# Will this change to a Trainium2 kernel pass its check?

The kernel runs 3 model parts in a row (beit, dsv2, gptneo) on the 8 cores of one Trainium2 chip. It is written with Tile and Bass and kept as a source tree under src/, which a build step joins into one file. The check builds it, runs it in the instruction-level simulator with the race detector on, and compares the outputs with a reference. The source before the change passes.

## The change

~~~diff
--- a/src/beit/weights.py
+++ b/src/beit/weights.py
@@ -3,6 +3,7 @@
 from src.common.norms import fold_gain
 from src.common.types import ALU
 from src.common.vectors import load
+EARLY = 5
 INTO = ("g_a", "b_a")
 VECS = ("b_o", "ls_a", "g_m", "b_m", "b_down", "ls_m")
 def vec(b, name):
@@ -23,13 +24,13 @@
     for n, name in enumerate(("w_q", "w_k", "w_v")):
         k.nc.sync.dma_start(b.wqkv[:, n], k.ins["beit_" + name][:, :].rearrange("(p j) n -> p j n", j=J))
 def out(k, b):
-    k.stream.load([(b.wo, [(b.wo[:], k.ins["beit_w_o"][:, :].rearrange("(r p) n -> p r n", p=128))])])
+    k.stream.load([(b.wo, [(b.wo[:], k.ins["beit_w_o"][:, :].rearrange("(r p) n -> p r n", p=128))])], depth=EARLY)
 def second(k, b):
     i = k.ins
     k.stream.load([
         (b.wup, [(b.wup[:], i["beit_w_up"][:, :].rearrange("(j p) n -> p j n", p=128))]),
         (b.wdown, [(b.wdown[:], i["beit_w_down"][:, :].rearrange("(m p) n -> p m n", p=128))]),
-    ])
+    ], depth=EARLY)
 def bias(k, b):
     bias = vec(b, "b_a")
     b.bias_ps, b.row_ps = k.arena.ps("mix", [128, 2]), k.arena.ps("gemm", [1, 128])
--- a/src/common/stream.py
+++ b/src/common/stream.py
@@ -1,18 +1,21 @@
-RING = 4
+RING = 5
+PACE = 2
 LIMIT = 2048
 class Stream:
     def __init__(self, k):
-        self.k, self.turn = k, 0
+        self.k, self.count = k, 0
         self.ring = [k.tc.alloc_semaphore(f"stream{i}") for i in range(RING)]
-    def load(self, loads, after=None):
-        tc = self.k.tc
+    def load(self, loads, after=None, depth=PACE):
         for tile, pieces in loads:
-            sem = self.ring[self.turn % RING]
-            self.turn += 1
+            self.count += 1
             pieces = [part for dst, src in pieces for part in split(dst, src)]
-            with tc.tile_critical(name=f"load{self.turn}", done={(sem, 16 * len(pieces)): [tile]}) as section:
-                for dst, src in pieces:
-                    self.k.nc.sync.dma_start(dst, src).then_inc(sem, 16)
+            turns = [self.ring[i % depth] for i in range(len(pieces))]
+            done = {(sem, 16 * turns.count(sem)): [tile] for sem in dict.fromkeys(turns)}
+            with self.k.tc.tile_critical(name=f"load{self.count}", done=done) as section:
+                for i, (dst, src) in enumerate(pieces):
+                    if i >= depth:
+                        self.k.nc.sync.wait_ge(turns[i], 16 * (i // depth))
+                    self.k.nc.sync.dma_start(dst, src).then_inc(turns[i], 16)
             if after:
                 self.k.order.wait(section, after)
 def split(dst, src):
~~~

## Review

The diff rewrites Stream.load so that one load spreads its pieces over several ring semaphores, with waits on the sync queue inside the critical section. Which lines of src/common/stream.py surround that hunk, and how does split cut a piece, so that the number of pieces per load can be counted?

~~~text
$ cat -n src/common/stream.py | sed -n '1,50p'
1	RING = 4
2	LIMIT = 2048
3	class Stream:
4	    def __init__(self, k):
5	        self.k, self.turn = k, 0
6	        self.ring = [k.tc.alloc_semaphore(f"stream{i}") for i in range(RING)]
7	    def load(self, loads, after=None):
8	        tc = self.k.tc
9	        for tile, pieces in loads:
10	            sem = self.ring[self.turn % RING]
11	            self.turn += 1
12	            pieces = [part for dst, src in pieces for part in split(dst, src)]
13	            with tc.tile_critical(name=f"load{self.turn}", done={(sem, 16 * len(pieces)): [tile]}) as section:
14	                for dst, src in pieces:
15	                    self.k.nc.sync.dma_start(dst, src).then_inc(sem, 16)
16	            if after:
17	                self.k.order.wait(section, after)
18	def split(dst, src):
19	    width = 2 * dst.shape[-1]
20	    if len(dst.shape) == 2 or width > LIMIT:
21	        if width <= LIMIT:
22	            return [(dst, src)]
23	        step = LIMIT // 2
24	        cols = [slice(a, min(a + step, dst.shape[-1])) for a in range(0, dst.shape[-1], step)]
25	        if len(dst.shape) == 2:
26	            return [(dst[:, c], src[:, c]) for c in cols]
27	        return [(dst[:, i, c], src[:, i, c]) for i in range(dst.shape[1]) for c in cols]
28	    step, n = max(1, LIMIT // width), dst.shape[1]
29	    return [(dst[:, a:min(a + step, n)], src[:, a:min(a + step, n)]) for a in range(0, n, step)]
~~~

Lines 1-29 show one semaphore per load before the change, rotating over RING = 4, and split cuts a three-dimensional piece into chunks of at most LIMIT = 2048 bytes per partition row. Hazard: with the change, successive loads reuse stream0 onward. Which lines in src/ call stream.load, or touch the ring, wait_ge and order.wait?

~~~text
$ grep -rnE 'stream\.|\bStream\b|order\.wait|wait_ge|tile_critical|\.turn\b|RING' src
src/gptneo/weights.py:11:    k.stream.load([(g.k_past, [(g.k_past[:], rows("k_past"))]), (g.v_past, [(g.v_past[:], rows("v_past"))])], after)
src/gptneo/weights.py:14:    k.stream.load([
src/schedule.py:72:    k.stream.load(d.loads[:count], after)
src/schedule.py:85:        vectors.turn(k, b.turned_vecs, b.vec_rows)
src/schedule.py:89:        vectors.turn(k, d.gains, d.gain_rows)
src/schedule.py:90:        vectors.turn(k, g.vecs, g.vec_rows)
src/schedule.py:218:        gptneo_keys.turn(k, g, range(0, 4))
src/common/section.py:31:        with self.k.tc.tile_critical(name=self.name, done=done) as section:
src/common/section.py:38:                        getattr(nc, engine).wait_ge(sems[other], n)
src/common/stream.py:1:RING = 4
src/common/stream.py:3:class Stream:
src/common/stream.py:5:        self.k, self.turn = k, 0
src/common/stream.py:6:        self.ring = [k.tc.alloc_semaphore(f"stream{i}") for i in range(RING)]
src/common/stream.py:10:            sem = self.ring[self.turn % RING]
src/common/stream.py:11:            self.turn += 1
src/common/stream.py:13:            with tc.tile_critical(name=f"load{self.turn}", done={(sem, 16 * len(pieces)): [tile]}) as section:
src/common/stream.py:17:                self.k.order.wait(section, after)
src/common/machine.py:6:from src.common.stream import Stream
src/common/machine.py:14:        self.stream = Stream(self)
src/common/exchange.py:15:        self.k, self.turn = k, 0
src/common/exchange.py:18:        self.turn ^= 1
src/common/exchange.py:19:        with self.k.tc.collective(replica_groups=GROUPS, shared_outs=list(dsts), sems=len(dsts), stream=f"lane{self.turn}") as cc:
src/beit/weights.py:26:    k.stream.load([(b.wo, [(b.wo[:], k.ins["beit_w_o"][:, :].rearrange("(r p) n -> p r n", p=128))])])
src/beit/weights.py:29:    k.stream.load([
src/dsv2/close.py:27:    k.order.wait(dma, after)
src/dsv2/weights.py:18:    k.stream.load([(d.wkv_raw, [(d.wkv_raw[:], by_group(k.ins["dsv2_w_kv"][:, :]))])])
src/dsv2/weights.py:20:    k.stream.load([(d.wq_raw, [(d.wq_raw[:], by_group(k.ins["dsv2_w_q"][:, :]))])])
src/dsv2/weights.py:22:    k.stream.load([(d.wlift, [(d.wlift[:], by_group(k.ins["dsv2_w_lift"][:, :]))])], after)
src/dsv2/weights.py:24:    k.stream.load([(d.wo2, [(d.wo2[:], k.ins["dsv2_w_o"][:, :].rearrange("(e p) n -> p e n", p=128))])], after)
src/dsv2/weights.py:36:    k.stream.load([(d.wd, [
~~~

The result lists the stream.load callers in gptneo, beit and dsv2 weights and at src/schedule.py:72. Open hazards: a count reached by another load's increments, a clear between loads sharing a semaphore, and an in-section wait that blocks sync. Where do the docs define tile_critical and its done argument?

~~~text
$ grep -rnE 'tile_critical|critical.*(sem|done|clear)|done=' docs
(library or docs, not printed)
~~~

The stream.load callers were listed, among them src/schedule.py:72 with a slice d.loads[:count] and an after argument. What is the order of the loads around src/schedule.py:72, and what after and sync-queue neighbours do they have?

~~~text
$ cat -n src/schedule.py | sed -n '50,115p'
50	    beit_weights.vectors(k, b)
51	    beit_weights.first(k, b)
52	    b.heads()
53	    beit_attention.load_bias(k, b)
54	    k.consts.build()
55	    me = k.nc.gpsimd.partition_id()
56	    beit_qkv.ones(k, b)
57	    beit_weights.out(k, b)
58	    d.tables()
59	    d.raw()
60	    d.attention_weights()
61	    d.moe_weights()
62	    g.vectors()
63	    beit_prologue.load_own(k, b, me)
64	    beit_weights.late_vectors(k, b)
65	    dsv2_weights.vectors(k, d, me)
66	    gptneo_weights.vectors(k, g)
67	    beit_weights.second(k, b)
68	    dsv2_weights.latents(k, d)
69	    dsv2_weights.queries(k, d)
70	    d.loads = dsv2_weights.experts(k, d)
71	def stream_experts(k, d, count, after):
72	    k.stream.load(d.loads[:count], after)
73	    d.loads = d.loads[count:]
74	def beit_heads(k, b, d):
75	    with k.exchange.open(b.mixR[:]) as (mix,):
76	        beit_prologue.run(k, b)
77	        beit_qkv.run(k, b)
78	        dsv2_fold.natural(k, d)
79	        beit_attention.run(k, b)
80	        beit_merge.send(b, mix)
81	def beit_merged(k, b, d, g):
82	    b.middle()
83	    b.boxes()
84	    with k.exchange.open(*(t[:] for t in b.h2R)) as boxes:
85	        vectors.turn(k, b.turned_vecs, b.vec_rows)
86	        beit_prologue.turn_own(k, b)
87	        beit_merge.prepare(k, b)
88	        beit_weights.fold_up(k, b)
89	        vectors.turn(k, d.gains, d.gain_rows)
90	        vectors.turn(k, g.vecs, g.vec_rows)
91	        dsv2_fold.tables(k, d)
92	        for i in range(2):
93	            ps = beit_merge.project(k, b, i)
94	            norm = beit_ffn.norm(k, b, i, boxes[i])
95	            beit_merge.add(k, b, i, ps)
96	            next(norm)
97	            finish(norm)
98	def entry(k, b, d):
99	    b.ffn()
100	    b.close()
101	    d.boxes()
102	    d.entry()
103	    with k.exchange.open(*(t[:] for t in (*b.partR, *d.nR, *d.kvR))) as (p0, p1, n0, n1, kv0, kv1):
104	        beit_close.prepare(k, b)
105	        k.order.landed("h2", b.h2R[0][:])
106	        stream_experts(k, d, 2, after="h2")
107	        dsv2_fold.weights(k, d, False, range(8))
108	        dsv2_fold.weights(k, d, True, range(0, 4))
109	        beit_ffn.up(k, b, 0, before=ACT.Gelu_apprx_tanh)
110	        beit_ffn.down(k, b, 0, range(8), engines=("scalar",))
111	        beit_ffn.send(b, 0, p0)
112	        beit_ffn.up(k, b, 1, after=EXP_LN)
113	        k.order.landed("part", b.partR[0][:])
114	        dsv2_weights.lift(k, d, after="part")
115	        dsv2_enter.residual(d, b.y0T)
~~~

src/schedule.py shows the load order: beit out (line 57), beit second (67), dsv2 latents and queries (68-69), then expert loads after "h2" (106). The grep pointed to programming-models/02-tile.md, lines 118-160, for critical sections and done. What do these lines say about shared semaphores, section entry and in-section waits?

~~~text
$ cat -n docs/trainium-docs/programming-models/02-tile.md | sed -n '112,172p'
(library or docs, not printed)
~~~

For a semaphore listed in done=, the page states that its value on entry is added to the waits in the body, and that an increment made by this core is held until the count of the section before is complete; a tile listed under more than one key needs each of them. Open: how the library enforces this with several semaphores per section. Where in lib/concourse are done's semaphores counted and checked?

~~~text
$ grep -rnE 'done_sem|sems_done|listed (value|sem)|def tile_critical|section_sem|MAX_SEM|max_sem|sem.*(max|limit)' lib/concourse
(library or docs, not printed)
~~~

The same page leaves the tile shapes open, which decide the pieces per load in split. Hazard: a wait count not matching the body's increments, or a tile placed on shared memory. Where are wo, wup, wdown, wkv_raw, wq_raw, wlift and wo2 placed, and who uses them?

~~~text
$ grep -rnE '\b(wo|wup|wdown|wkv_raw|wq_raw|wlift|wo2)\b' src
src/gptneo/close.py:14:        chain(nc, ps[:, m, :], [(g.wo[:, e, m * 128:(m + 1) * 128], g.mix[:, e, :]) for e in range(HEADS)])
src/gptneo/plan.py:12:        self.wo = sb("w_a", 24 * KB, [P, HEADS, N * P], BF, "wo3")
src/gptneo/weights.py:16:        (g.wo, [(g.wo[:], by_group("w_o"))]),
src/beit/merge.py:17:        chain(k.nc, ps[:, j, :], [(b.wo[:, r, j * 128:(j + 1) * 128], b.mixR[:, r, at:at + n]) for r in range(CORES)])
src/beit/plan.py:9:        self.wo = sb("w_a", 6 * KB, [P, CORES, J * P], BF, "wo")
src/beit/plan.py:10:        self.wup = sb("w_a", 22 * KB, [P, J, HID], BF, "wup")
src/beit/plan.py:11:        self.wdown = sb("w_a", 30 * KB, [P, M, J * P], BF, "wdown")
src/beit/weights.py:26:    k.stream.load([(b.wo, [(b.wo[:], k.ins["beit_w_o"][:, :].rearrange("(r p) n -> p r n", p=128))])])
src/beit/weights.py:30:        (b.wup, [(b.wup[:], i["beit_w_up"][:, :].rearrange("(j p) n -> p j n", p=128))]),
src/beit/weights.py:31:        (b.wdown, [(b.wdown[:], i["beit_w_down"][:, :].rearrange("(m p) n -> p m n", p=128))]),
src/beit/weights.py:52:        chain(nc, ps[:, m:m + 1], [(b.wup[:, j, m * 128:(m + 1) * 128], vec(b, "b_m")[:, j:j + 1]) for j in range(J)])
src/beit/weights.py:54:    fold_gain(k, nc.vector, b.wup[:], vec(b, "g_m"), J)
src/beit/ffn.py:20:        full = s.pe([ps[m], b.wup, b.h2R[i]], lambda m=m, v=view: chain(nc, v, [(b.wup[:, j, m * 128:(m + 1) * 128], b.h2R[i][:, :, j, :]) for j in range(J)]))
src/beit/ffn.py:32:            [b.wdown, b.hid[i]], lambda ps, j=j: chain(nc, view(ps), [(b.wdown[:, m, j * 128:(j + 1) * 128], b.hid[i][:, m]) for m in range(M)]),
src/dsv2/merge.py:12:            [d.wo2, d.mix2[i]], lambda ps, m=m: chain(nc, ps[:, 0:SET], [(d.wo2[:, e, m * 128:(m + 1) * 128], d.mix2[i][:, e, :]) for e in range(HEADS)]),
src/dsv2/plan.py:19:        self.wq_raw = sb("w_raw", 0, [P, N, HEADS * QDIM], BF, "wq_raw")
src/dsv2/plan.py:20:        self.wkv_raw = sb("w_raw", 12 * KB, [P, N, L * P + 64], BF, "wkv_raw")
src/dsv2/plan.py:25:        self.wlift = sb("w_att", 0, [P, L, HEADS * (NOPE + VDIM)], BF, "wlift")
src/dsv2/plan.py:26:        self.wo2 = sb("w_att", 4 * KB, [P, HEADS, N * P], BF, "wo2")
src/dsv2/fold.py:6:    raw, eff = (d.wq_raw, d.wq) if query else (d.wkv_raw, d.wkv)
src/dsv2/lift.py:5:    heads = d.wlift[:].rearrange("p l (h c) -> p l h c", h=HEADS)
src/dsv2/lift.py:12:    heads = d.wlift[:].rearrange("p l (h c) -> p l h c", h=HEADS)
src/dsv2/weights.py:18:    k.stream.load([(d.wkv_raw, [(d.wkv_raw[:], by_group(k.ins["dsv2_w_kv"][:, :]))])])
src/dsv2/weights.py:20:    k.stream.load([(d.wq_raw, [(d.wq_raw[:], by_group(k.ins["dsv2_w_q"][:, :]))])])
src/dsv2/weights.py:22:    k.stream.load([(d.wlift, [(d.wlift[:], by_group(k.ins["dsv2_w_lift"][:, :]))])], after)
src/dsv2/weights.py:24:    k.stream.load([(d.wo2, [(d.wo2[:], k.ins["dsv2_w_o"][:, :].rearrange("(e p) n -> p e n", p=128))])], after)
~~~

Neither list showed the counting code; lib/concourse/tile_rust.pyi:849 holds the declaration of tile_critical. The tile shapes came from the plan files. Open: whether that declaration limits waits in the body or several semaphores under one tile. What does its text at lines 849-910 require?

~~~text
$ cat -n lib/concourse/tile_rust.pyi | sed -n '845,915p'
(library or docs, not printed)
~~~

The stream.load grep named k.order.wait at src/common/stream.py:17 and order.landed stands at src/schedule.py:105. Hazard: the sync queue blocking in one load while another waits on it. Which lines define landed and wait, put DMAs on sync, allocate semaphores, or give priorities?

~~~text
$ grep -rnE 'def landed|def wait|add_manual_dep|alloc_semaphore|nc\.sync|"sync"|priority|TileContext|def sb|alloc_sbuf|no_sync_barrier|def load' src
src/common/section.py:43:    return {e: k.tc.alloc_semaphore(f"section_{e}") for e in ENGINES}
src/common/arena.py:27:    def sb(self, region, at, shape, dtype, name, bufs=1):
src/common/stream.py:6:        self.ring = [k.tc.alloc_semaphore(f"stream{i}") for i in range(RING)]
src/common/stream.py:7:    def load(self, loads, after=None):
src/common/stream.py:15:                    self.k.nc.sync.dma_start(dst, src).then_inc(sem, 16)
src/common/order.py:8:    def landed(self, name, ap):
src/common/order.py:13:    def wait(self, inst, name):
src/common/order.py:15:        self.tc.add_manual_dep(inst.ins if isinstance(inst, bass.BassInstruction) else inst, self.marks[name].ins.name, info, reason=f"behind {name}")
src/common/vectors.py:2:def load(k, rows, sources):
src/beit/prologue.py:7:def load(k, b):
src/beit/prologue.py:9:        k.nc.sync.dma_start(b.x[i][:], k.ins["beit_x"][i * 128:(i + 1) * 128, :])
src/beit/prologue.py:10:def load_own(k, b, me):
src/beit/close.py:29:        k.nc.sync.dma_start(k.outs[0][first:first + CORES * n, :].rearrange("(r t) d -> r t d", t=n), boxes[i][:, at:at + n, :])
src/beit/attention.py:8:def load_bias(k, b):
src/beit/attention.py:13:        k.nc.sync.dma_start(b.raw_bias[:, h, :], skewed)
src/beit/weights.py:24:        k.nc.sync.dma_start(b.wqkv[:, n], k.ins["beit_" + name][:, :].rearrange("(p j) n -> p j n", j=J))
src/dsv2/moe_up.py:7:    nc.sync.dma_start(d.grow[:], k.ins["dsv2_gates"][:, :].rearrange("t x -> x t"))
src/dsv2/close.py:26:    dma = k.nc.sync.dma_start(k.outs[1][i * SET:(i + 1) * SET, :], rows[:, :])
src/build.py:158:def load(name):
~~~

The declaration only gives done's type; src/common/order.py:13-15 turns after into a manual dependency of the section on the marked instruction. Sync DMAs stand in beit, dsv2 and close files. Hazard: src/build.py joins the files, so EARLY or PACE could collide. Where else do those names, the region constants, sizes and RING stand?

~~~text
$ grep -rnE '\b(EARLY|PACE|LIMIT|count|HID|QDIM|HEADS|NOPE|VDIM) = |\b(EARLY|PACE)\b|^[A-Z, ]+ = .*[0-9]|namespace|prefix|rename|w_raw|w_att' src
src/gptneo/config.py:2:B, D, HEAD, PAST, EPS = 16, 2048, 128, 128, 1e-5
src/gptneo/config.py:3:HEADS = 2
src/gptneo/config.py:5:N = D // 128
src/gptneo/config.py:6:SCALE = 0.0884
src/gptneo/plan.py:4:KB = 1024
src/gptneo/plan.py:15:        self.v_past = sb("w_att", 0, [P, PAIRS, HEAD], BF, "v_past")
src/gptneo/keys.py:2:BATCH = 8
src/common/section.py:5:        self.ops, self.count = [], dict.fromkeys(ENGINES, 0)
src/common/arena.py:4:KB = 1024
src/common/arena.py:5:BANK = 2 * KB
src/common/arena.py:9:    "w_raw": (44 * KB, 30 * KB),
src/common/arena.py:11:    "w_att": (90 * KB, 12 * KB),
src/common/arena.py:15:BANKS = {"tr": (0, 2), "score": (2, 2), "gemm": (4, 2), "mix": (6, 1), "stat": (7, 1)}
src/common/arena.py:38:        first, count = BANKS[group]
src/common/arena.py:40:            first, count = first + bank, 1
src/common/stream.py:1:RING = 4
src/common/stream.py:2:LIMIT = 2048
src/common/rows.py:2:BLOCK = 8
src/common/root.py:4:NODE = 128
src/common/root.py:14:            count = sum(get_dma_mask_from_physical(physical(first + r), to).bit_count() for r in range(CORES))
src/common/consts.py:2:MASKED = -1.0e30
src/common/exchange.py:2:GROUPS = [list(range(8))]
src/common/types.py:2:BF = mybir.dt.bfloat16
src/common/types.py:7:P = 128
src/common/types.py:8:CORES = 8
src/beit/config.py:2:T, D, HEAD, EPS = 512, 1024, 64, 1e-6
src/beit/config.py:3:HEADS = 2
src/beit/config.py:4:J = D // 128
src/beit/config.py:5:TILES = T // 128
src/beit/config.py:6:HID = 512
src/beit/config.py:7:M = HID // 128
src/beit/config.py:8:SCALE = 0.125
src/beit/config.py:9:OWN = 64
src/beit/config.py:10:PIECES = ((128, 24, 0), (320, 24, 24), (0, 16, 48))
src/beit/config.py:11:SETS = ((0, 24), (24, 40))
src/beit/plan.py:4:KB = 1024
src/beit/plan.py:60:        places = (("w_raw", 28 * KB), ("w_a", 6 * KB))
src/dsv2/config.py:2:T, D, EPS = 384, 2048, 1e-6
src/dsv2/config.py:3:SETS = 2
src/dsv2/config.py:4:OWN = 24
(69 lines in all)
~~~

Callers at src/dsv2/weights.py:18-36 use the default depth PACE = 2, and those at lines 22 and 24 pass after. Open: whether each piece's destination lies in the tile that done lists. What do lines 10-60 of that file load, and in which order?

~~~text
$ cat -n src/dsv2/weights.py | sed -n '1,60p'
1	import concourse.bass as bass
2	from src.common.vectors import load
3	from src.dsv2.config import EXPERT, L, MIXED, N, OWN, PART, SET, SETS, SHARED, T
4	def by_group(ap):
5	    return ap.rearrange("(n p) c -> p n c", p=128)
6	def gain(d, name):
7	    at = {"g_a": 0, "g_m": N, "g_c": 2 * N}[name]
8	    return d.gains[:, at:at + (L if name == "g_c" else N)]
9	def vectors(k, d, me):
10	    nc, i = k.nc, k.ins
11	    load(k, d.gain_rows, [i["dsv2_" + name][:] for name in ("g_a", "g_m", "g_c")])
12	    for n, name in enumerate(("cos", "sin")):
13	        table = i["dsv2_" + name]
14	        nc.gpsimd.dma_start(d.staged[:, n, 0:T // 128, :], table[:, :].rearrange("(i p) c -> p i c", p=128))
15	        for s in range(SETS):
16	            nc.gpsimd.dma_start(d.staged[0:OWN, n, T // 128 + s, :], table[bass.ds(me * OWN + SET * s, OWN), :])
17	def latents(k, d):
18	    k.stream.load([(d.wkv_raw, [(d.wkv_raw[:], by_group(k.ins["dsv2_w_kv"][:, :]))])])
19	def queries(k, d):
20	    k.stream.load([(d.wq_raw, [(d.wq_raw[:], by_group(k.ins["dsv2_w_q"][:, :]))])])
21	def lift(k, d, after):
22	    k.stream.load([(d.wlift, [(d.wlift[:], by_group(k.ins["dsv2_w_lift"][:, :]))])], after)
23	def out(k, d, after):
24	    k.stream.load([(d.wo2, [(d.wo2[:], k.ins["dsv2_w_o"][:, :].rearrange("(e p) n -> p e n", p=128))])], after)
25	def experts(k, d):
26	    loads = []
27	    for parts, name in ((d.wg, "dsv2_w_gate"), (d.wu, "dsv2_w_up")):
28	        src = by_group(k.ins[name][0])
29	        loads += [(part, [(part[:], src[:, i * PART:(i + 1) * PART])]) for i, part in enumerate(parts)]
30	    for tile, name in ((d.wsg, "dsv2_w_sg"), (d.wsu, "dsv2_w_su")):
31	        loads.append((tile, [(tile[:], by_group(k.ins[name][:, :]))]))
32	    return loads
33	def down(k, d, after):
34	    expert, shared = k.ins["dsv2_w_down"][0], k.ins["dsv2_w_sd"]
35	    whole, (a, s) = EXPERT // 128, MIXED
36	    k.stream.load([(d.wd, [
37	        (d.wd[:, 0:whole, :], expert[0:whole * 128, :].rearrange("(k p) n -> p k n", p=128)),
38	        (d.wd[:, whole, :], shared[0:128, :]),
39	        (d.wd[0:a, whole + 1, :], expert[whole * 128:EXPERT, :]),
40	        (d.wd[a:a + s, whole + 1, :], shared[128:SHARED, :]),
41	    ])], after)
~~~

Lines 25-41 show each load's pieces lie in its listed tile; the name grep shows KB and HEADS repeated in several modules, with no line for EARLY or PACE. Open: whether build.py keeps module constants apart, also in default arguments, and what marks an after dependency. Which lines decide these?

~~~text
$ grep -rnE 'def .*=[A-Z]{2,}|ast\.|marks|tc\.tile\(|tc\.alloc|DependencyInfo|DependencyClass|exec\(|globals' src
src/common/section.py:21:            self.last.setdefault(id(t), (t, {}))[1][engine] = ticket[1]
src/common/section.py:27:        for tile, counts in self.last.values():
src/common/section.py:43:    return {e: k.tc.alloc_semaphore(f"section_{e}") for e in ENGINES}
src/common/stream.py:6:        self.ring = [k.tc.alloc_semaphore(f"stream{i}") for i in range(RING)]
src/common/order.py:5:        self.k, self.tc, self.marks = k, k.tc, {}
src/common/order.py:7:        self.marks[name] = inst
src/common/order.py:14:        info = mybir.DependencyInfo(mybir.DependencyClass.Sync, mybir.DependencyReason.DATA)
src/common/order.py:15:        self.tc.add_manual_dep(inst.ins if isinstance(inst, bass.BassInstruction) else inst, self.marks[name].ins.name, info, reason=f"behind {name}")
src/dsv2/moe_up.py:21:def run(k, d, i, tiles, banks=FOUR, before=None, after=None, idle=0):
src/build.py:6:module's names by string (globals(), getattr on a module), assignments to another module's names.
src/build.py:15:FUNCS = (ast.FunctionDef, ast.AsyncFunctionDef, ast.Lambda)
src/build.py:16:COMPS = (ast.ListComp, ast.SetComp, ast.DictComp, ast.GeneratorExp)
src/build.py:28:        if isinstance(n, (ast.FunctionDef, ast.AsyncFunctionDef, ast.ClassDef)):
src/build.py:30:        elif isinstance(n, (ast.Import, ast.ImportFrom)):
src/build.py:33:            todo += [x for x in ast.walk(n) if isinstance(x, ast.NamedExpr)]
src/build.py:34:        elif not isinstance(n, ast.Lambda):
src/build.py:35:            if isinstance(n, ast.Name) and not isinstance(n.ctx, ast.Load):
src/build.py:37:            if isinstance(n, (ast.ExceptHandler, ast.MatchAs, ast.MatchStar)) and n.name:
src/build.py:39:            todo += ast.iter_child_nodes(n)
src/build.py:46:        self.tree = ast.parse(self.text, str(path_of(name)))
src/build.py:49:        for n in ast.walk(self.tree):
src/build.py:50:            ours = isinstance(n, ast.ImportFrom) and (n.level or (n.module or "").split(".")[0] == "src")
src/build.py:51:            ours = ours or isinstance(n, ast.Import) and any(a.name.split(".")[0] == "src" for a in n.names)
src/build.py:57:                    if isinstance(n, ast.Import):
src/build.py:65:            elif isinstance(n, ast.ImportFrom) and n.module == "__future__":
src/build.py:86:        if isinstance(n, ast.Attribute) and isinstance(n.value, ast.Name) and n.value.id in self.modules and not local(n.value.id):
src/build.py:87:            assert isinstance(n.ctx, ast.Load) and n.lineno == n.end_lineno, f"{at}: not supported"
src/build.py:92:        if isinstance(n, ast.Name):
src/build.py:98:        if isinstance(n, (ast.Import, ast.ImportFrom)):
src/build.py:107:        if isinstance(n, ast.Global):
src/build.py:110:        if isinstance(n, (ast.FunctionDef, ast.AsyncFunctionDef, ast.ClassDef)) and not local(n.name) and n.name in self.own:
src/build.py:112:            self.edit(n.lineno, line.index(n.name.encode(), line.index(b"class " if isinstance(n, ast.ClassDef) else b"def ", n.col_offset) + 4), n.name, self.prefix + n.name)
src/build.py:122:            mine -= {g for x in ast.walk(n) if isinstance(x, ast.Global) for g in x.names}
src/build.py:126:        elif isinstance(n, ast.ClassDef):
src/build.py:133:            mine = {x.id for g in n.generators for x in ast.walk(g.target) if isinstance(x, ast.Name)}
src/build.py:135:            for x in ast.iter_child_nodes(n):
src/build.py:142:            for x in ast.iter_child_nodes(n):
~~~

The grep showed the build parsing modules and prefixing their own names, and src/dsv2/moe_up.py:21 already using a constant as a default, so a name collision is unlikely. It did not show what is marked beyond src/common/order.py:7-15. For wo, src/beit/plan.py:9 with J = 8 gives 2 * 1024 = 2048 bytes, hence 8 pieces; waits for pieces 5 to 7 are 16. Does the changed kernel pass?

## Verdict

1. The change spreads the pieces of a load over up to depth semaphores and makes sync wait before reusing one. Before, a load used one semaphore, rotating over four (src/common/stream.py:10-15).
2. Count reached by other increments: piece i follows i // depth pieces on its semaphore, and the wait is 16 * (i // depth). Reuse is therefore serial inside a load. wo has 8 pieces at depth 5 (src/beit/plan.py:9; split, src/common/stream.py:28-29), so pieces 5 to 7 wait for 16 from pieces 0 to 2.
3. Reuse between loads: for a semaphore listed in done=, the Tile page says that its value on entry is added to the waits in the body and that an increment made by this core is held until the count of the section before is complete. This covers depth 5 followed by depth 2 (src/schedule.py:57-70).
4. Early read or overwrite: done lists the tile under each semaphore used, with its full count, and the page requires all keys.
5. Blocked queue, the heaviest risk: the added waits on sync are for DMAs that sync started earlier in program order. The after dependency stays on the section (src/common/order.py:13-15), and marks such as h2 are traced before their loads (src/schedule.py:105-106). A cycle is unlikely; the scheduled order was not seen, so this stays open with low weight.
6. Names: the build prefixes module names; a collision is unlikely. Semaphore capacity, for one more semaphore, was not read and stays open with low weight.

Forecast: passes.

## The check

~~~text
tile_stack_beit_dsv2_gptneo.py: 47 modules, 1689 lines
Relative error of output 0 in the simulator: 3.499e-03
Relative error of output 1 in the simulator: 6.287e-03
Relative error of output 2 in the simulator: 6.807e-03
1 passed
~~~

## What the pass rests on

The check passed, with errors of at most 6.807e-03. The safety of readers likely rests on done listing the tile under each semaphore, since the in-body waits leave the last piece on each semaphore unwaited. Do the docs say how the race detector judges a DMA write and a read that nothing orders?

~~~text
$ grep -rnE '[Rr]ace detector|RaceCondition|SemaphoreRace' docs
(library or docs, not printed)
~~~

The break is to touch the done line of the changed load. Which lines of the changed src/common/stream.py hold done, turns and the waits?

~~~text
$ grep -rnE 'done|turns|depth' src/common/stream.py
8:    def load(self, loads, after=None, depth=PACE):
12:            turns = [self.ring[i % depth] for i in range(len(pieces))]
13:            done = {(sem, 16 * turns.count(sem)): [tile] for sem in dict.fromkeys(turns)}
14:            with self.k.tc.tile_critical(name=f"load{self.count}", done=done) as section:
16:                    if i >= depth:
17:                        self.k.nc.sync.wait_ge(turns[i], 16 * (i // depth))
18:                    self.k.nc.sync.dma_start(dst, src).then_inc(turns[i], 16)
~~~

The edit keeps all counts and waits and lists the tile only under the load's first semaphore. Does a reader of a loaded tile then collide with pieces on the other semaphores?

Line 13 of src/common/stream.py lists the tile under each semaphore that carries its pieces, so that a later access that depends on the load waits for all of them. With the tile under turns[0] alone, the other semaphores keep their counts with an empty list, and for this load the listing makes a reader wait just for the pieces on stream0. The 8 pieces of wo leave pieces 1 to 4, 6 and 7 on other semaphores. By this listing alone, readers are not ordered after the DMA writes of pieces 6 and 7, and the race detector should report a data race between a DMA write and a read.

~~~diff
--- a/src/common/stream.py
+++ b/src/common/stream.py
@@ -10,7 +10,7 @@
             self.count += 1
             pieces = [part for dst, src in pieces for part in split(dst, src)]
             turns = [self.ring[i % depth] for i in range(len(pieces))]
-            done = {(sem, 16 * turns.count(sem)): [tile] for sem in dict.fromkeys(turns)}
+            done = {(sem, 16 * turns.count(sem)): [tile] if sem is turns[0] else [] for sem in dict.fromkeys(turns)}
             with self.k.tc.tile_critical(name=f"load{self.count}", done=done) as section:
                 for i, (dst, src) in enumerate(pieces):
                     if i >= depth:
~~~

Data race likely: the build should pass, and the run should stop with RaceCondition between a sync DMA write of a streamed weight tile and a later read of it by a compute engine.

~~~text
tile_stack_beit_dsv2_gptneo.py: 47 modules, 1689 lines
E   concourse.bass_interp.WorkerRaceCondition: Worker process crashed during simulation: 1 (exit code 1), 2 (exit code 1), 3 (exit code 1), 4 (exit code 1), 5 (exit code 1), 6 (exit code 1), 7 (exit code 1), 8 (exit code 1)
E   Worker 1 raised bass_rust.RaceCondition: Single-core race (core 0)
E   READ(wup_104) without proper synchronization with prior op WRITE(wup_104) that updates stream1 to 48, but this READ only waited on stream1 >= 32. The prior op is SDMA packets on HWDGE queue of SP (qSPDynamicHW) engines 0,1,2,3,4,5,6,7,8,9,10,11,12,13,14,15 (#18 on engine 0).
E   Prior Instruction I-266 :  SP DMACopy wait:S[stream1]>=32 out=[dt.bfloat16@wup_104_set+1024:[[4096, 128], [512, 2], [1, 512]]] in=[dt.bfloat16@beit_w_up_set+131072:[[512, 128], [65536, 2], [1, 512]]] queue=qSPDynamicHW mode=Copy oob_is_err=True cce_op=AluOpType.bypass single_packet=False ant_dge_precooked=True  update:S[stream1]+=16 layer=timed_kernel
E   Current Instruction I-5534 :  PE Ldweights in=[dt.bfloat16@wup_104_set+1024:[[4096, 128], [1, 128]]] tile_size=(128, 128) tile_position=(0, 0)  layer=timed_kernel
E   Prior WRITE AP: PhysicalAccessPattern(ap=[[4096, 128], [512, 2], [1, 512]], offset=1024, dtype=dt.bfloat16, dynamic_ap_info=None, memref='wup_104', memsetref='wup_104_set', shape_register=None, bass_ap=None)
E   Current READ AP: PhysicalAccessPattern(ap=[[4096, 128], [1, 128]], offset=1024, dtype=dt.bfloat16, dynamic_ap_info=None, memref='wup_104', memsetref='wup_104_set', shape_register=None, bass_ap=None)
E   Shadow view of prior WRITE:184
E   Shadow view of current READ:475
E   Prior Instruction Traceback:
E     File "test_sim_stack_beit_dsv2_gptneo.py", line 1161, in test_tile_stack_beit_dsv2_gptneo
E       _rtest()
E     File "test_sim_stack_beit_dsv2_gptneo.py", line 867, in test_tile_stack_beit_dsv2_gptneo
E       _ret = tile_stack_beit_dsv2_gptneo_kernel(tc, ins, outs)
E     File "src/main.py:8, in tile_stack_beit_dsv2_gptneo_kernel
E       schedule__run(tc, ins, outs)
E     File "src/schedule.py:39, in schedule__run
E       schedule__begin(k, b, d, g)
E     File "src/schedule.py:67, in schedule__begin
E       beit_weights__second(k, b)
E     File "src/beit/weights.py:30, in beit_weights__second
E       k.stream.load([
E     File "src/common/stream.py:18, in load
E       self.k.nc.sync.dma_start(dst, src).then_inc(turns[i], 16)
E   Current Instruction Traceback:
E     File "test_sim_stack_beit_dsv2_gptneo.py", line 1161, in test_tile_stack_beit_dsv2_gptneo
E       _rtest()
E     File "test_sim_stack_beit_dsv2_gptneo.py", line 867, in test_tile_stack_beit_dsv2_gptneo
E       _ret = tile_stack_beit_dsv2_gptneo_kernel(tc, ins, outs)
E     File "src/main.py:8, in tile_stack_beit_dsv2_gptneo_kernel
E       schedule__run(tc, ins, outs)
E     File "src/schedule.py:41, in schedule__run
E       schedule__beit_merged(k, b, d, g)
E     File "src/schedule.py:88, in schedule__beit_merged
E       beit_weights__fold_up(k, b)
E     File "src/beit/weights.py:53, in beit_weights__fold_up
E       common_gemm__chain(nc, ps[:, m:m + 1], [(b.wup[:, j, m * 128:(m + 1) * 128], beit_weights__vec(b, "b_m")[:, j:j + 1]) for j in range(beit_config__J)])
E     File "src/common/gemm.py:4, in common_gemm__chain
E       inst = nc.tensor.matmul(out, lhsT, rhs, start=first and i == 0, stop=last and i == end)
E   caused by RuntimeError: in instruction I-5534: OpDebugInfo(OpDebugInfoData { op_name: None, tensorizer_id: None, filename: Some("tile_stack_beit_dsv2_gptneo.py"), lineno: Some(528), bass_funcname: Some("common_gemm__chain"), kernel_name: Some("test_tile_stack_beit_dsv2_gptneo:timed_kernel"), 
E   (The other workers' errors are in this exception's `raised`, and on stderr.)
1 failed
~~~

## Why

In the changed src/common/stream.py, line 13 lists the tile under each semaphore that its pieces increment, with that semaphore's full count. With done=, programming-models/02-tile.md takes a tile listed under more than one key as finished once every key is reached, counting values from the section's entry. The break kept the counts and waits but listed the tile under turns[0] alone. RaceCondition followed: a PE Ldweights from fold_up read wup having waited for stream1 >= 32, while the sync DMA's write brought stream1 to 48. The runs do not isolate the waits at lines 16-17 or the sharing of semaphores between loads. In the source before the change and the version that passed, each streamed tile was listed under the full count of every semaphore its pieces incremented; listing it under just the first of several failed.

Read before the verdict: src/common/stream.py:1-50, src/schedule.py:50-115, docs/trainium-docs/programming-models/02-tile.md:112-172, lib/concourse/tile_rust.pyi:845-915, src/dsv2/weights.py:1-60.
